# Will this change to a Trainium2 kernel pass its check?

The kernel runs 3 model parts in a row (siglip, confl, internlm) on the 8 cores of one Trainium2 chip. It is written with Tile and Bass and kept as a source tree under src/, which a build step joins into one file. The check builds it, runs it in the instruction-level simulator with the race detector on, and compares the outputs with a reference. The source before the change passes.

## The change

~~~diff
--- a/src/common/plan.py
+++ b/src/common/plan.py
@@ -50,7 +50,7 @@
                 ("cw_pw1", BF, 128, 2, 8, 128), ("cw_pw2", BF, 128, 1, 1024), ("cw_f2up", BF, 128, 8, 512), ("cw_f2down", BF, 128, 4, 1024))
     yield chain(128480, 144864, ("iw_qkv", BF, 128, 16, 512))
     yield chain(144864, 153056, ("v1", BF, 128, 32, 128))
-    yield chain(175584, SLAB, ("kTc", BF, 128, 128, 128), ("ics", BF, 128, 2, 64))
+    yield chain(175584, SLAB, ("kTc", BF, 128, 128, 128), ("ics", BF, 128, 3, 64))
     yield chain(191968, 208352, ("rowT", BF, 1, 1920), ("sg_qkv", BF, 128, 3, 9, 144))
 def tables():
     for part in (constants, owner, exchange, scratch, weights):
--- a/src/internlm/qkv.py
+++ b/src/internlm/qkv.py
@@ -29,33 +29,35 @@
         x = t.matmul(a.f32(0), hI[:, c % 8, :], a["iw_qkv"][:, c, :], start=c == 0, stop=c == K - 1)
         c == 11 and hook()
     x.then_inc(s.il_pe, 1)
-def rotate(nc, a, s, stream):
+def angles(nc, a, stream):
+    nc.vector.wait_ge(*stream.at(plan.ICOS))
+    nc.vector.wait_ge(*stream.at(plan.ISIN))
+    nc.vector.tensor_scalar(a["ics"][:, 2, :], a["ics"][:, 1, :], -1.0, None, ALU.mult)
+def rotate(nc, a, s):
     t, v, ps = nc.tensor, nc.vector, a.f32(0)
-    v.wait_ge(*stream.at(plan.ICOS))
-    v.wait_ge(*stream.at(plan.ISIN))
     v.wait_ge(s.il_pe, 2)
     qk = ps[:, 0:384].rearrange("p (n z e) -> p n z e", n=3, z=2)
-    cos, sin = (a["ics"][:, i, :].unsqueeze(1).broadcast_to([128, 3, 64]) for i in range(2))
-    t1, t2, rot = (a[n][:, :].rearrange("p (n z e) -> p n z e", n=3, z=2) for n in ("it1", "it2", "rot"))
+    cos = a["ics"][:, 0, :].unsqueeze(1).broadcast_to([128, 6, 64])
+    t1, t2 = a["it1"], a["it2"]
+    v.tensor_tensor(t1[:, :].rearrange("p (n e) -> p n e", n=6), ps[:, 0:384].rearrange("p (n e) -> p n e", n=6), cos, ALU.mult)
     for z in range(2):
-        v.tensor_tensor(t1[:, :, z, :], qk[:, :, z, :], cos, ALU.mult)
-        v.tensor_tensor(t2[:, :, z, :], qk[:, :, 1 - z, :], sin, ALU.mult)
+        sin = a["ics"][:, 2 - z, :].unsqueeze(1).broadcast_to([128, 3, 64])
+        v.tensor_tensor(t2[:, :].rearrange("p (n z e) -> p n z e", n=3, z=2)[:, :, z, :], qk[:, :, 1 - z, :], sin, ALU.mult)
     v.drain()
-    for z in range(2):
-        v.tensor_tensor(rot[:, :, z, :], t1[:, :, z, :], t2[:, :, z, :], ALU.add if z else ALU.subtract)
-    v.drain()
-    v.tensor_copy(a["qb"][:, :], a["rot"][:, 0:256]).then_inc(s.il_dve, 1)
+    v.tensor_tensor(a["qb"][:, :], t1[:, 0:256], t2[:, 0:256], ALU.add).then_inc(s.il_dve, 1)
     t.wait_ge(s.il_dve, 3)
     pt = a.b16(1, 256)
     for g in range(2):
         x = t.transpose(pt[:, g * 128 : g * 128 + 128], a["qb"][:, g * 128 : g * 128 + 128], a["ident"][:, :])
     x.then_inc(s.il_pe, 1)
+    v.tensor_tensor(a["rot"][:, 256:384], t1[:, 256:384], t2[:, 256:384], ALU.add)
     v.tensor_copy(a["vN"][:, :], ps[:, 384:512])
+    v.wait_ge(s.il_pe, 3)
+    v.tensor_copy(a["qI"][:, :, :], pt.rearrange("p (g b) -> p b g", g=2)).then_inc(s.il_dve, 1)
+    v.drain()
     k = a["rot"][:, 256:384].unsqueeze(1).broadcast_to([128, 2, 128])
-    prod = a["it1"][:, 0:256].rearrange("p (g e) -> p g e", g=2)
-    v.tensor_tensor(prod, a["rot"][:, 0:256].rearrange("p (g e) -> p g e", g=2), k, ALU.mult)
-    v.wait_ge(s.il_pe, 3)
+    prod = t1[:, 0:256].rearrange("p (g e) -> p g e", g=2)
+    v.tensor_tensor(prod, a["qb"][:, :].rearrange("p (g e) -> p g e", g=2), k, ALU.mult)
     v.drain()
-    v.tensor_copy(a["qI"][:, :, :], pt.rearrange("p (g b) -> p b g", g=2)).then_inc(s.il_dve, 1)
     v.tensor_reduce(a["snew"][:, :], prod, AX.X, ALU.add)
 
--- a/src/schedule.py
+++ b/src/schedule.py
@@ -50,7 +50,7 @@
     tables.expand(nc, a, s, stream, a["taps"])
     cqkv.clear(nc, a, s)
     sff.down(nc, a, s, stream, 0, {})
-    sff.up(nc, a, s, stream, 1, up_bias, {2: lambda: take(0), 4: lambda: go(0, 1, 0)})
+    sff.up(nc, a, s, stream, 1, up_bias, {3: lambda: take(0), 4: lambda: go(0, 1, 0)})
     sff.down(nc, a, s, stream, 1, {1: lambda: out(0, 1)})
     table(nc, a, ACT.Silu, 1)
     tables.turn(nc, a, s)
@@ -87,6 +87,7 @@
     iqkv.fold(nc, a, s, stream, C("ilm_g0"), 0)
     conv.taps(nc, a, s)
     iqkv.fold(nc, a, s, stream, C("ilm_g1"), 1)
+    iqkv.angles(nc, a, stream)
     for c in (3, 4):
         keys.chunk(nc, a, s, stream, c, (2, 3))
     conv.norm(nc, a, s, C1)
@@ -125,7 +126,7 @@
     iqkv.project(nc, a, s, 6, got)
     table(nc, a, ACT.Exp, 5)
     own.average(nc, a, s, 0, 5)
-    iqkv.rotate(nc, a, s, stream)
+    iqkv.rotate(nc, a, s)
     chain.final(nc, a, s, 0, 5)
     nc.gpsimd.wait_ge(s.y_dve, 4)
     outputs.send(nc, s, full[1], a["y1_0"][:, :], 0, s.yout1)
~~~

## Review

The change enlarges "ics" from 2 to 3 rows in src/common/plan.py, adds iqkv.angles, rewrites rotate and moves take(0) from slot 2 to slot 3. Question for this read: where does the memory plan place "ics", "kTc" and their neighbours, and what does chain check?

~~~text
$ cat -n src/common/plan.py | sed -n '1,80p'
1	from concourse import mybir
2	BF, F = mybir.dt.bfloat16, mybir.dt.float32
3	SLAB = 208896
4	def chain(o, end, *items):
5	    out = {}
6	    for name, dtype, *shape in items:
7	        n = 4 if dtype == F else 2
8	        for s in shape[1:]:
9	            n *= s
10	        out[name] = (o, shape, dtype)
11	        o += -(-n // 32) * 32
12	    assert o <= end, (items[0][0], o, end)
13	    return out
14	def constants():
15	    yield chain(0, 2176, ("ident", BF, 128, 128), ("sel", BF, 128, 2, 32), ("gsum", F, 128, 128), ("selg", BF, 4, 128),
16	                ("perm", BF, 128, 128), ("fold", F, 128, 32), ("ident32", F, 128, 128), ("junk", F, 128, 8))
17	    yield chain(2176, 11072, ("biasA", BF, 128, 9), ("gainA", F, 128, 9), ("colC", BF, 128, 96), ("vecS", F, 128, 64),
18	                ("vecC", F, 128, 96), ("taps", F, 128, 15), ("brow", BF, 4, 8, 288), ("qkvb", F, 128, 6), ("biasL", BF, 128, 4, 256))
19	def owner():
20	    both = lambda name, dtype, n: ((name + "0", dtype, 128, n), (name + "1", dtype, 128, n))
21	    yield chain(11072, 22528, ("xown", F, 128, 2, 288), *both("xn", BF, 288), *both("tmp", F, 288), ("normO", BF, 128, 2, 256),
22	                *both("hsend", BF, 288), ("st", F, 128, 2, 6), ("mv", F, 128, 2, 2), ("tot", F, 128, 2, 4), ("nw", F, 128, 2, 2, 4),
23	                *both("y0_", BF, 288), *both("y1_", BF, 256), ("y2", BF, 128, 256))
24	def exchange():
25	    both = lambda name, *shape: ((name + "0", BF, *shape), (name + "1", BF, *shape))
26	    yield chain(22528, 55296, *both("hall", 128, 8, 288), *both("part", 128, 2, 1152), *both("recv", 128, 2, 1152), *both("hid", 128, 5, 256))
27	    yield chain(22528, 50176, ("h1", BF, 128, 9, 512), ("xnat", BF, 128, 4, 1152), ("xn1_0", BF, 128, 1152), ("xn1_1", BF, 128, 1152),
28	                ("st1", F, 128, 4, 3, 6), ("mv1", F, 128, 4, 2), ("nx1", F, 128, 2, 2), ("nw1", F, 128, 2, 2, 2), ("x64", BF, 64, 1152))
29	    yield chain(50176, 55296, ("y2all", BF, 128, 8, 256))
30	def scratch():
31	    yield chain(55296, 67776, ("qT", BF, 128, 2, 512), ("kT", BF, 128, 2, 512), ("V", BF, 128, 4, 144), ("P", BF, 128, 3, 512),
32	                ("PT", BF, 128, 2, 512), ("mixT", BF, 128, 2, 512), ("sm", F, 128, 4, 4))
33	    yield chain(55296, 67776, ("rowS", BF, 1, 5632))
34	    yield chain(67776, 86272, ("cs", BF, 128, 2, 4, 32), ("cexp", BF, 128, 8, 128), ("cosT", BF, 128, 512), ("sinT", BF, 128, 512),
35	                ("swap", BF, 128, 128), ("diag", BF, 128, 15, 128), ("uT", BF, 128, 526), ("qraw", BF, 128, 512), ("kraw", BF, 128, 512),
36	                ("vraw", BF, 128, 2, 256), ("rt", F, 128, 2, 256), ("sig", F, 128, 2, 256), ("cst", F, 128, 4, 6), ("cmv", F, 128, 4, 2),
37	                ("csq", F, 128, 2, 4), ("ctot", F, 128, 2, 4), ("cstall", F, 128, 8, 8), ("cn", BF, 128, 4, 128))
38	    yield chain(68288, 70336, ("inverse", BF, 128, 3, 128))
39	    yield chain(77536, 86272, ("rowL", BF, 4, 10, 256))
40	    yield chain(67776, 86272, ("hI", BF, 128, 8, 128), ("it1", F, 128, 384), ("it2", F, 128, 384), ("rot", F, 128, 384), ("vN", BF, 128, 128),
41	                ("snew", F, 128, 2), ("qb", BF, 128, 256), ("qI", BF, 128, 128, 2), ("sT", F, 128, 256), ("im", F, 128, 4), ("isum", F, 128, 8),
42	                ("iP", F, 128, 2, 128), ("iPb", BF, 128, 2, 128), ("idiag", BF, 128, 2, 128), ("iPT", BF, 128, 128, 2), ("mixI", BF, 128, 256))
43	def weights():
44	    yield chain(86272, 94464, ("normS", BF, 128, 4, 288), ("normL", BF, 128, 8, 256))
45	    yield chain(94880, 128480, ("sw_qkv", BF, 128, 3, 9, 144), ("sw_o", BF, 128, 2, 1152), ("sw_up", BF, 128, 9, 538), ("sw_down", BF, 128, 5, 1152))
46	    yield chain(94464, 102656, ("v0", BF, 128, 32, 128))
47	    yield chain(102656, 110848, ("iw_o", BF, 128, 2, 2048))
48	    yield chain(112096, 128480, ("v2", BF, 128, 32, 128), ("v3", BF, 128, 32, 128))
49	    yield chain(128480, 175584, ("cw_f1up", BF, 128, 8, 512), ("cw_f1down", BF, 128, 4, 1024), ("cw_qkv", BF, 128, 3, 8, 128), ("cw_o", BF, 128, 1, 1024),
50	                ("cw_pw1", BF, 128, 2, 8, 128), ("cw_pw2", BF, 128, 1, 1024), ("cw_f2up", BF, 128, 8, 512), ("cw_f2down", BF, 128, 4, 1024))
51	    yield chain(128480, 144864, ("iw_qkv", BF, 128, 16, 512))
52	    yield chain(144864, 153056, ("v1", BF, 128, 32, 128))
53	    yield chain(175584, SLAB, ("kTc", BF, 128, 128, 128), ("ics", BF, 128, 2, 64))
54	    yield chain(191968, 208352, ("rowT", BF, 1, 1920), ("sg_qkv", BF, 128, 3, 9, 144))
55	def tables():
56	    for part in (constants, owner, exchange, scratch, weights):
57	        yield from part()
~~~

By line 53, "kTc" fills 128*128*2 = 32768 bytes from 175584 to 208352, so "ics" with 3*64*2 = 384 bytes ends at 208736, below SLAB 208896 (line 3). Question for this read: what surrounds the moved take(0) in src/schedule.py?

~~~text
$ cat -n src/schedule.py | sed -n '1,80p'
1	from concourse import mybir
2	from src import prologue
3	from src.common import outputs, own, plan, vectors
4	from src.common.arena import Arena
5	from src.common.sems import Sems
6	from src.common.stream import Stream
7	from src.common.warm import table, warm
8	from src.confl import attn, chain, conv, ff, tables
9	from src.confl import plan as cplan
10	from src.confl import qkv as cqkv
11	from src.internlm import keys, mix, scores, spread
12	from src.internlm import plan as iplan
13	from src.internlm import qkv as iqkv
14	from src.siglip import attn as sattn
15	from src.siglip import chain as schain
16	from src.siglip import ff as sff
17	from src.siglip import start
18	ACT = mybir.ActivationFunctionType
19	BF = mybir.dt.bfloat16
20	TAIL = """junk hI it1 it2 rot vN snew qb qI sT im isum iP iPb idiag iPT hall1 ident ident32 ics iw_qkv kTc xown
21	recv0 sel st mv tot nw tmp0 normO gsum y1_0 y1_1"""
22	LAST = "vN idiag iPT v0 v1 v2 v3 mixI iw_o part0 recv0 perm y1_1 sel y2 y2all"
23	LATER = "y2 y2all mixI y1_0 hI it1 it2 rot vN snew qb qI sT im isum iP iPb idiag iPT".split()
24	def blocks(nc, a, s, stream, vs, vc, vt, full):
25	    S, C = (lambda n: a["vecS"][:, vs.col[n] :]), (lambda n: a["vecC"][:, vc.col[n] :])
26	    C1 = lambda n: C(n)[:, 0:1]
27	    key = lambda c: keys.chunk(nc, a, s, stream, c, (4, 7))
28	    got = lambda h, k, factor: chain.collect(nc, a, s, h, k, factor)
29	    take = lambda h: chain.handover(nc, a, s, h, 1, 288)
30	    go = lambda h, k, n: chain.settle(nc, a, s, h, k, n)
31	    out = lambda h, k: own.launch(nc, a, s, h, k, 256)
32	    def finish():
33	        vectors.keep(nc, a.f32(7, vs.w), a["vecS"][:, 0 : vs.w], (s.vec_pe, 2), s.vec_dve)
34	        for eng in (nc.scalar, nc.vector, nc.tensor):
35	            eng.wait_ge(s.vec_dve, 1)
36	    start.run(nc, a, s, stream, S("b_q"), finish)
37	    sattn.run(nc, a, s, stream)
38	    table(nc, a, ACT.Gelu_apprx_tanh, 0)
39	    schain.collect(nc, a, s, 0)
40	    schain.settle(nc, a, s, 0)
41	    own.launch(nc, a, s, 0, 0, 288)
42	    nc.tensor.wait_ge(s.at_x, 4)
43	    tables.norms(nc, a, s, stream)
44	    nc.vector.wait_ge(s.tab_act, 11)
45	    nc.tensor.wait_ge(s.tab_act, 11)
46	    schain.collect(nc, a, s, 1)
47	    up_bias = a["vecS"][:, vs.col["b_up"] : vs.col["b_up"] + 4], S("b_up_t")
48	    sff.up(nc, a, s, stream, 0, up_bias, {0: lambda: schain.settle(nc, a, s, 1), 1: lambda: own.launch(nc, a, s, 1, 0, 288)})
49	    prologue.columns(nc, a, s, vt, vc)
50	    tables.expand(nc, a, s, stream, a["taps"])
51	    cqkv.clear(nc, a, s)
52	    sff.down(nc, a, s, stream, 0, {})
53	    sff.up(nc, a, s, stream, 1, up_bias, {2: lambda: take(0), 4: lambda: go(0, 1, 0)})
54	    sff.down(nc, a, s, stream, 1, {1: lambda: out(0, 1)})
55	    table(nc, a, ACT.Silu, 1)
56	    tables.turn(nc, a, s)
57	    up1 = lambda h, hooks: ff.up(nc, a, s, stream, h, "f1", 10 + 4 * h, 2, C("b_f1up"), cplan.F1UP, hooks)
58	    down1 = lambda h, hooks: ff.down(nc, a, s, stream, h, "f1", 10 + 4 * h, (24 + 4 * h, 18 + 4 * h, 6), cplan.F1DOWN, hooks)
59	    up1(0, {2: lambda: take(1), 3: lambda: go(1, 1, 0)})
60	    down1(0, {0: lambda: out(1, 1)})
61	    nc.tensor.wait_ge(s.tab_dve, 3)
62	    key(0)
63	    up1(1, {1: lambda: got(0, 2, 0.5), 2: lambda: go(0, 2, 1), 3: lambda: own.launch(nc, a, s, 0, 2, 256, False)})
64	    down1(1, {})
65	    cqkv.project(nc, a, s, stream, 0, 3, (26, 6), C1, {1: lambda: got(1, 2, 0.5), 2: lambda: go(1, 2, 1)})
66	    out(1, 2)
67	    cqkv.rotate(nc, a, s, 0)
68	    cqkv.project(nc, a, s, stream, 1, 3, (26, 6), C1)
69	    table(nc, a, ACT.Exp, 2)
70	    cqkv.rotate(nc, a, s, 1)
71	    for h in range(2):
72	        outputs.send(nc, s, full[0], a[f"y0_{h}"][:, :], h, s.yout0)
73	    attn.run(nc, a, s, stream, 8, 4, (32, 26, 6))
74	    table(nc, a, ACT.Sigmoid, 3)
75	    for h in range(2):
76	        got(h, 3, 1.0)
77	        go(h, 3, 2)
78	        out(h, 3)
79	    key(1)
80	    nc.tensor.wait_ge(s.dn_act, 30)
~~~

Line 53 of src/schedule.py holds the take(0) that moves. The lines did not show iqkv.fold or iqkv.rotate. Question: what stands around them after line 80?

~~~text
$ cat -n src/schedule.py | sed -n '80,159p'
80	    nc.tensor.wait_ge(s.dn_act, 30)
81	    nc.tensor.wait_ge(s.dn_dve, 10)
82	    conv.glu(nc, a, s, stream, 0, 4, C1)
83	    key(2)
84	    conv.glu(nc, a, s, stream, 1, 4, C1)
85	    table(nc, a, ACT.Silu, 4)
86	    nc.tensor.wait_ge(s.kt_act, 6)
87	    iqkv.fold(nc, a, s, stream, C("ilm_g0"), 0)
88	    conv.taps(nc, a, s)
89	    iqkv.fold(nc, a, s, stream, C("ilm_g1"), 1)
90	    for c in (3, 4):
91	        keys.chunk(nc, a, s, stream, c, (2, 3))
92	    conv.norm(nc, a, s, C1)
93	    nc.tensor.wait_ge(s.kt_act, 10)
94	    for j, h in enumerate((1, 0)):
95	        conv.project(nc, a, s, stream, h, (40 + 4 * j, 30 + 2 * j, 10 + 2 * j), {})
96	    nc.tensor.wait_ge(s.cv_dve, 4)
97	    for h in (1, 0):
98	        got(h, 4, 1.0)
99	        go(h, 4, 3)
100	        out(h, 4)
101	        key(6 - h)
102	    up2 = lambda j, h, hooks: ff.up(nc, a, s, stream, h, "f2", 18 + 4 * j, 5, C("b_f2up"), cplan.F2UP, hooks)
103	    down2 = lambda j, h, hooks, later=None: ff.down(nc, a, s, stream, h, "f2", 18 + 4 * j, (48 + 4 * j, 34 + 4 * j, 14), cplan.F2DOWN, hooks, later)
104	    up2(0, 1, {})
105	    down2(0, 1, {})
106	    up2(1, 0, {3: lambda: got(1, 5, 0.5)})
107	    def last_norm():
108	        own.average(nc, a, s, 1, 5)
109	        chain.final(nc, a, s, 1, 5)
110	        spread.square(nc, a, s)
111	    def last_spread():
112	        spread.average(nc, a, s, 11)
113	        spread.normalize(nc, a, s)
114	    rest = []
115	    down2(1, 0, {0: last_norm, 2: last_spread}, rest)
116	    spread.launch(nc, a, s)
117	    nc.gpsimd.wait_ge(s.gat[1], 96)
118	    for send in rest:
119	        send()
120	    key(7)
121	    warm(nc, a, 7, 0)
122	def tail(nc, a, s, stream, full):
123	    got = lambda: chain.collect(nc, a, s, 0, 5, 0.5)
124	    outputs.send(nc, s, full[1], a["y1_1"][:, :], 1, s.yout1)
125	    iqkv.project(nc, a, s, 6, got)
126	    table(nc, a, ACT.Exp, 5)
127	    own.average(nc, a, s, 0, 5)
128	    iqkv.rotate(nc, a, s, stream)
129	    chain.final(nc, a, s, 0, 5)
130	    nc.gpsimd.wait_ge(s.y_dve, 4)
131	    outputs.send(nc, s, full[1], a["y1_0"][:, :], 0, s.yout1)
132	    scores.cached(nc, a, s)
133	    scores.softmax(nc, a, s)
134	def run(tc, ins, outs):
135	    nc = tc.nc
136	    ins = {n: t[(slice(None),) * len(t.shape)] for n, t in ins.items()}
137	    a = Arena(nc, plan.SLAB)
138	    for table in plan.tables():
139	        a.place(table)
140	    s, stream = Sems(tc), Stream(tc)
141	    vs, vc, vt = vectors.Vectors(), vectors.Columns(), vectors.Vectors()
142	    full = [nc.dram_tensor(f"full{i}", list(o.shape), BF) for i, o in enumerate(outs[0:2])]
143	    with tc.tile_critical(name="blocks", done={(s.fin, 1): a.listed(None, range(8), LATER) + [full[0][:, :]]}):
144	        prologue.first(nc, a, s, stream, ins, vs, vc, vt)
145	        prologue.later(nc, a, s, stream, ins)
146	        blocks(nc, a, s, stream, vs, vc, vt, full)
147	        for sem, n in ((s.gat[1], 96), (s.y_dve, 3), (s.yout0, 16 * 8), (s.il_dve, 1), (s.dn_act, 42), (s.dn_dve, 14), (s.up_act, 26)):
148	            nc.sync.wait_ge(sem, n)
149	        for load in range(iplan.ISIN, iplan.ISIN + 4):
150	            nc.sync.wait_ge(*stream.at(load))
151	        nc.sync.nop().then_inc(s.fin, 1)
152	    outputs.store(nc.sync, outs[0], full[0])
153	    with tc.tile_critical(name="tail", done={(s.fin1, 1): a.listed(TAIL, (0, 1, 2, 3, 4, 5)) + [full[1][:, :]]}):
154	        tail(nc, a, s, stream, full)
155	        for sem, n in ((s.il_dve, 7), (s.yout1, 16 * 8)):
156	            nc.sync.wait_ge(sem, n)
157	        nc.sync.nop().then_inc(s.fin1, 1)
158	    outputs.store(nc.sync, outs[1], full[1])
159	    with tc.tile_critical(name="last", done={(s.fin2, 1): a.listed(LAST, (0, 1, 2, 3, 5, 6))}):
~~~

Lines 87 to 91 place the new angles after fold 1 and before key chunks 3 and 4; line 128 calls rotate in the block "tail". Question: what does src/internlm/qkv.py wait on, drain and increment in fold, project and rotate?

~~~text
$ cat -n src/internlm/qkv.py | sed -n '1,62p'
1	from concourse import mybir
2	from src.common import tokens
3	from src.common.exchange import ARRIVE
4	from src.internlm import plan
5	from src.internlm.config import K
6	ALU = mybir.AluOpType
7	AX = mybir.AxisListType
8	def fold(nc, a, s, stream, gains, t):
9	    v = nc.vector
10	    for i in range(3):
11	        v.wait_ge(*stream.at(plan.W + 2 * i + t))
12	    for c in range(8):
13	        w = a["iw_qkv"][:, 8 * t + c, :]
14	        x = v.tensor_scalar(w, w, gains[:, c : c + 1], None, ALU.mult)
15	    x.then_inc(s.il_fold, 1)
16	def project(nc, a, s, arrived, hook):
17	    t, v, hI = nc.tensor, nc.vector, a["hI"]
18	    v.wait_ge(s.gat[1], ARRIVE * arrived)
19	    nc.scalar.wait_ge(s.gat[1], ARRIVE * arrived)
20	    for half, eng, sem in ((0, v, s.il_dve), (1, nc.scalar, s.il_act)):
21	        for c in range(4 * half, 4 * half + 4):
22	            out, src = hI[:, c, :].rearrange("p (r i) -> p r i", r=8), tokens.tile(a["hall1"], c, 1)
23	            x = eng.copy(out, src) if half else eng.tensor_copy(out, src)
24	        x.then_inc(sem, 1)
25	    t.wait_ge(s.il_dve, 2)
26	    t.wait_ge(s.il_act, 1)
27	    t.wait_ge(s.il_fold, 2)
28	    for c in range(K):
29	        x = t.matmul(a.f32(0), hI[:, c % 8, :], a["iw_qkv"][:, c, :], start=c == 0, stop=c == K - 1)
30	        c == 11 and hook()
31	    x.then_inc(s.il_pe, 1)
32	def rotate(nc, a, s, stream):
33	    t, v, ps = nc.tensor, nc.vector, a.f32(0)
34	    v.wait_ge(*stream.at(plan.ICOS))
35	    v.wait_ge(*stream.at(plan.ISIN))
36	    v.wait_ge(s.il_pe, 2)
37	    qk = ps[:, 0:384].rearrange("p (n z e) -> p n z e", n=3, z=2)
38	    cos, sin = (a["ics"][:, i, :].unsqueeze(1).broadcast_to([128, 3, 64]) for i in range(2))
39	    t1, t2, rot = (a[n][:, :].rearrange("p (n z e) -> p n z e", n=3, z=2) for n in ("it1", "it2", "rot"))
40	    for z in range(2):
41	        v.tensor_tensor(t1[:, :, z, :], qk[:, :, z, :], cos, ALU.mult)
42	        v.tensor_tensor(t2[:, :, z, :], qk[:, :, 1 - z, :], sin, ALU.mult)
43	    v.drain()
44	    for z in range(2):
45	        v.tensor_tensor(rot[:, :, z, :], t1[:, :, z, :], t2[:, :, z, :], ALU.add if z else ALU.subtract)
46	    v.drain()
47	    v.tensor_copy(a["qb"][:, :], a["rot"][:, 0:256]).then_inc(s.il_dve, 1)
48	    t.wait_ge(s.il_dve, 3)
49	    pt = a.b16(1, 256)
50	    for g in range(2):
51	        x = t.transpose(pt[:, g * 128 : g * 128 + 128], a["qb"][:, g * 128 : g * 128 + 128], a["ident"][:, :])
52	    x.then_inc(s.il_pe, 1)
53	    v.tensor_copy(a["vN"][:, :], ps[:, 384:512])
54	    k = a["rot"][:, 256:384].unsqueeze(1).broadcast_to([128, 2, 128])
55	    prod = a["it1"][:, 0:256].rearrange("p (g e) -> p g e", g=2)
56	    v.tensor_tensor(prod, a["rot"][:, 0:256].rearrange("p (g e) -> p g e", g=2), k, ALU.mult)
57	    v.wait_ge(s.il_pe, 3)
58	    v.drain()
59	    v.tensor_copy(a["qI"][:, :, :], pt.rearrange("p (g b) -> p b g", g=2)).then_inc(s.il_dve, 1)
60	    v.tensor_reduce(a["snew"][:, :], prod, AX.X, ALU.add)
~~~

Lines 32 to 60 show that the qI increment came after the drain at line 58; in the change no drain stands between the vN copy of ps and it. Hazards so far: vN and ps readers at il_dve 4, the earlier wait for ICOS and ISIN, the moved take(0). Question: where are the ICOS and ISIN loads issued?

~~~text
$ cat -n src/internlm/plan.py | sed -n '1,60p'
1	KEYS = 43
2	W = KEYS + 8
3	WO, ICOS, ISIN = range(W + 6, W + 9)
4	VALS = (KEYS - 1, W + 9, W + 10, W + 11)
5	KB, VB = 16, 32
6	def vectors(vec, ins):
7	    for t in range(2):
8	        vec.add(f"ilm_g{t}", ins["internlm_g_a"][1024 * t : 1024 * t + 1024], 8)
9	def keys(nc, a, stream, ins, chunks):
10	    src = ins["internlm_k_past"].rearrange("b k s e -> s (b k) e")
11	    for c in chunks:
12	        stream.load(nc.sync, KEYS + c, a["kTc"][:, KB * c : KB * c + KB, :], src[:, KB * c : KB * c + KB, :])
13	def values(nc, a, stream, ins, c):
14	    src = ins["internlm_v_past"].rearrange("b k s e -> s (b k) e")
15	    stream.load(nc.sync, VALS[c], a[f"v{c}"][:, :, :], src[:, VB * c : VB * c + VB, :])
16	def weights(nc, a, stream, ins):
17	    lo, i = 0, W
18	    for n in ("w_q", "w_k", "w_v"):
19	        w = ins[f"internlm_{n}"]
20	        for t in range(2):
21	            out = a["iw_qkv"][:, 8 * t : 8 * t + 8, lo : lo + w.shape[1]]
22	            stream.load(nc.sync, i, out, w[1024 * t : 1024 * t + 1024, :].rearrange("(p c) n -> p c n", c=8))
23	            i += 1
24	        lo += w.shape[1]
25	def last(nc, a, stream, ins):
26	    stream.load(nc.sync, WO, a["iw_o"][:, :, :], ins["internlm_w_o"].rearrange("(g p) n -> p g n", p=128))
27	    for i, n in ((ICOS, "cos"), (ISIN, "sin")):
28	        stream.load(nc.sync, i, a["ics"][:, i - ICOS, :], ins[f"internlm_{n}"].broadcast_to([128, 64]))
~~~

Lines 25 to 28 of src/internlm/plan.py load "iw_o", then cos, then sin on nc.sync in function last. Stream.load itself is unread. Question: does Stream.load wait on anything, and what does at return?

~~~text
$ grep -rnE . src/common/stream.py
1:RING = 16
2:class Stream:
3:    def __init__(self, tc):
4:        self.ring = [tc.alloc_semaphore(f"load{i}") for i in range(RING)]
5:    def at(self, i):
6:        return self.ring[i % RING], 16 * (i // RING + 1)
7:    def load(self, eng, i, out, in_):
8:        if i >= RING:
9:            eng.wait_ge(self.ring[i % RING], 16 * (i // RING))
10:        eng.dma_start(out=out, in_=in_).then_inc(self.ring[i % RING], 16)
~~~

Stream.load waits for load i-16 only: ISIN is 51+8 = 59, ring 11, count 64. The lines of src/internlm/plan.py did not show the caller of last. Question: which waits that bear on "ics" do the full lines of src/prologue.py hold?

~~~text
$ cat -n src/prologue.py | sed -n '1,70p'
1	from src.common import consts, vectors
2	from src.confl import plan as cplan
3	from src.internlm import plan as iplan
4	from src.siglip import entry, qkv
5	from src.siglip import plan as splan
6	def first(nc, a, s, stream, ins, vs, vc, vt):
7	    splan.vectors(vs, ins)
8	    vectors.load(nc.scalar, vs, a["rowS"], s.vec_in)
9	    splan.load(nc, a, stream, ins)
10	    consts.make(nc, a, s)
11	    nc.sync.wait_ge(*stream.at(splan.WV))
12	    splan.load_rest(nc, a, s, stream, ins)
13	    pid = nc.sync.partition_id()
14	    cplan.load(nc, a, stream, ins, pid)
15	    cplan.vectors(vc, vt, ins, pid)
16	    iplan.vectors(vc, ins)
17	    vectors.load(nc.sync, vt, a["rowT"], s.vec_in3)
18	    vectors.load_columns(nc.sync, vc, a["colC"], s.vec_in2)
19	    nc.tensor.wait_ge(s.con_dve, 1)
20	    ps, loaded = a.f32(7, vs.w), (s.vec_in, 16 * len(vs.loads))
21	    vectors.columns(nc, a, vs, a["rowS"], ps, loaded, s.vec_pe, slice(0, 18))
22	    nc.scalar.wait_ge(s.vec_pe, 1)
23	    nc.scalar.copy(a["biasA"][:, :], ps[:, 0:9])
24	    nc.scalar.copy(a["gainA"][:, :], ps[:, 9:18]).then_inc(s.col_act, 1)
25	    qkv.clear(nc, a, s)
26	    entry.residual_load(nc, a, s, ins, nc.gpsimd.partition_id())
27	    nc.tensor.wait_ge(s.col_act, 1)
28	    vectors.columns(nc, a, vs, a["rowS"], ps, loaded, s.vec_pe, slice(18, None))
29	def later(nc, a, s, stream, ins):
30	    nc.sync.wait_ge(s.v_pe, 4)
31	    iplan.values(nc, a, stream, ins, 0)
32	    nc.sync.wait_ge(s.vec_pe, 3)
33	    nc.sync.wait_ge(s.up_pe, 1)
34	    iplan.keys(nc, a, stream, ins, range(6))
35	    nc.sync.wait_ge(s.gat[1], 48)
36	    iplan.keys(nc, a, stream, ins, range(6, 8))
37	    iplan.weights(nc, a, stream, ins)
38	    iplan.last(nc, a, stream, ins)
39	    nc.sync.wait_ge(s.dn_pe, 40)
40	    nc.sync.wait_ge(s.conv, 16)
41	    iplan.values(nc, a, stream, ins, 1)
42	    nc.sync.wait_ge(s.gat[0], 80)
43	    iplan.values(nc, a, stream, ins, 2)
44	    iplan.values(nc, a, stream, ins, 3)
45	def columns(nc, a, s, vt, vc):
46	    vectors.columns(nc, a, vt, a["rowT"], a.f32(4, 15), (s.vec_in3, 16), s.vec_pe)
47	    vectors.keep(nc, a.f32(4, 15), a["taps"][:, :], (s.vec_pe, 3), s.vec_dve)
48	    vectors.keep(nc, a["colC"][:, 0 : vc.w], a["vecC"][:, 0 : vc.w], (s.vec_in2, 16 * len(vc.loads)), s.vec_dve)
49	    for eng in (nc.scalar, nc.vector):
50	        eng.wait_ge(s.vec_dve, 3)
~~~

Loads 57 to 59 follow the weights in src/prologue.py lines 37 and 38 with no sync wait but those inside Stream.load; fold waits for the weights. Next hazard is take(0). The lines of src/schedule.py showed take as chain.handover(h, 1, 288) and go as chain.settle. Question: which banks, tiles and counts do handover and settle of src/confl/chain.py use?

~~~text
$ cat -n src/confl/chain.py | sed -n '1,70p'
1	from src.common import own
2	from src.confl.config import EPS, W
3	MOVES = ((0, 0, 256, 0, 0), (1, 0, 32, 0, 256), (1, 32, 224, 1, 0), (2, 0, 64, 1, 224), (2, 64, 192, 2, 0), (3, 0, 96, 2, 192), (3, 96, 160, 3, 0))
4	def collect(nc, a, s, h, k, factor):
5	    own.total(nc, a, s, h, k, W)
6	    own.update(nc, a, s, h, k, W, factor)
7	def handover(nc, a, s, h, k, Ws):
8	    v, t, x, y, ps = nc.vector, nc.tensor, a["xown"][:, h, :], a[f"y0_{h}"], a.f32(own.BANK + h, Ws)
9	    own.total(nc, a, s, h, k, Ws)
10	    v.drain()
11	    v.wait_ge(s.own_pe[h], 2 * k + 1)
12	    v.tensor_tensor(y[:, :], ps, x[:, 0:Ws], own.ALU.add).then_inc(s.y_dve, 1)
13	    t.wait_ge(s.y_dve, h + 1)
14	    for g, lo, n, src, first in MOVES:
15	        i = t.matmul(ps[32 * g : 32 * g + 32, lo : lo + n], a["ident"][:, 32 * src : 32 * src + 32], y[:, first : first + n], start=True, stop=True, skip_group_check=True)
16	    i.then_inc(s.hand_pe, 1)
17	    v.wait_ge(s.hand_pe, h + 1)
18	    v.tensor_copy(x[:, 0:W], ps[:, 0:W])
19	    v.drain()
20	    own.rows(nc, a, s, h, W)
21	def norm(a, n):
22	    return (a["normL"][:, 2 * n, :], a["normL"][:, 2 * n + 1, :]) if n < 4 else (a["normO"][:, 0, :], a["normO"][:, 1, :])
23	def settle(nc, a, s, h, k, n):
24	    own.average(nc, a, s, h, k)
25	    own.normalize(nc, a, s, h, k, W, EPS, *norm(a, n))
26	    own.prepare(nc, a, h, a["biasL"][:, n, :], (0.5, 1.0, 1.0, 0.5)[n])
27	def final(nc, a, s, h, k):
28	    v, x, tmp, (gain, bias) = nc.vector, a["xown"][:, h, 0:W], a[f"tmp{h}"][:, 0:W], norm(a, 4)
29	    mean, r = own.moments(nc, a, s, h, k, EPS)
30	    v.scalar_tensor_tensor(tmp, x, mean, gain, own.ALU.subtract, own.ALU.mult)
31	    v.drain()
32	    v.scalar_tensor_tensor(a[f"y1_{h}"][:, :], tmp, r, bias, own.ALU.mult, own.ALU.add).then_inc(s.y_dve, 1)
~~~

The lines of src/confl/chain.py showed handover running own.total, own.rows and settle running own.average, whose bodies are still unread. Question: which engines, banks and own_pe counts do these use in src/common/own.py?

~~~text
$ cat -n src/common/own.py | sed -n '1,80p'
1	from concourse import mybir
2	from src.common import exchange
3	from src.common.exchange import ARRIVE
4	from src.common.rsqrt import rsqrt
5	ALU = mybir.AluOpType
6	BANK = 5
7	def total(nc, a, s, h, k, W):
8	    t, ps, recv, sel = nc.tensor, a.f32(BANK + h, W), a[f"recv{h}"], a["sel"]
9	    t.wait_ge(s.own_dve[h], 2 * k)
10	    for u in range(2):
11	        t.wait_ge(s.sct[h][u], ARRIVE * (k + 1))
12	        for g in range(4):
13	            i = t.matmul(ps[32 * g : 32 * g + 32, :], sel[:, u, :], recv[:, u, g * W : g * W + W], start=u == 0, stop=u == 1, skip_group_check=True)
14	    i.then_inc(s.own_pe[h], 1)
15	def prepare(nc, a, h, bias, factor=1.0):
16	    x = a["xown"][:, h, 0 : bias.shape[1]]
17	    nc.vector.scalar_tensor_tensor(x, bias, factor, x, ALU.mult, ALU.add)
18	def update(nc, a, s, h, k, W, factor=1.0):
19	    v, x = nc.vector, a["xown"][:, h, 0:W]
20	    v.drain()
21	    v.wait_ge(s.own_pe[h], 2 * k + 1)
22	    v.scalar_tensor_tensor(x, a.f32(BANK + h, W), factor, x, ALU.mult, ALU.add)
23	    v.drain()
24	    rows(nc, a, s, h, W)
25	def rows(nc, a, s, h, W):
26	    v, st, mv = nc.vector, a["st"][:, h, :], a["mv"][:, h, :]
27	    v.bn_stats(st, a["xown"][:, h, 0:W])
28	    v.drain()
29	    v.bn_aggr(mv, st)
30	    v.drain()
31	    v.scalar_tensor_tensor(mv[:, 1:2], mv[:, 0:1], mv[:, 0:1], mv[:, 1:2], ALU.mult, ALU.add).then_inc(s.own_dve[h], 1)
32	def average(nc, a, s, h, k):
33	    nc.tensor.wait_ge(s.own_dve[h], 2 * k + 1)
34	    nc.tensor.matmul(a.f32(BANK + h, 2), a["gsum"][:, :], a["mv"][:, h, :], start=True, stop=True).then_inc(s.own_pe[h], 1)
35	def moments(nc, a, s, h, k, eps):
36	    v, ps, tot = nc.vector, a.f32(BANK + h, 2), a["tot"][:, h, :]
37	    v.wait_ge(s.own_pe[h], 2 * k + 2)
38	    v.tensor_scalar(tot[:, 1:2], ps[:, 1:2], eps, None, ALU.add)
39	    v.drain()
40	    v.scalar_tensor_tensor(tot[:, 2:3], ps[:, 0:1], ps[:, 0:1], tot[:, 1:2], ALU.mult, ALU.subtract)
41	    return ps[:, 0:1], rsqrt(v, tot[:, 2:3], a["nw"][:, h, :, 0:1])
42	def normalize(nc, a, s, h, k, W, eps, gain, bias):
43	    v, xn, tmp, K = nc.vector, a[f"xn{h}"][:, 0:W], a[f"tmp{h}"][:, 0:W], W // 32
44	    mean, r = moments(nc, a, s, h, k, eps)
45	    v.scalar_tensor_tensor(tmp, a["xown"][:, h, 0:W], mean, gain, ALU.subtract, ALU.mult)
46	    v.drain()
47	    v.scalar_tensor_tensor(xn, tmp, r, bias, ALU.mult, ALU.add)
48	    v.drain()
49	    v.transpose(a[f"hsend{h}"][:, 0:W].rearrange("p (c t) -> p c t", c=K), xn.rearrange("p (q c) -> p c q", c=K)).then_inc(s.own_dve[h], 1)
50	def launch(nc, a, s, h, k, W, hold=True):
51	    nc.gpsimd.wait_ge(s.own_dve[h], 2 * k + 2)
52	    exchange.gather(nc, s, a[f"hall{h}"][:, :, 0:W], a[f"hsend{h}"][:, 0:W], s.gat[h])
53	    if hold:
54	        nc.gpsimd.wait_ge(s.gat[h], ARRIVE * (k + 1))
~~~

take uses BANK 5. The order after il_dve 4 is still open. Question: which banks and tiles does src/internlm/scores.py read and write once il_dve reaches 4, and what does it await before reading "snew"?

~~~text
$ cat -n src/internlm/scores.py | sed -n '1,60p'
1	from concourse import mybir
2	from src.internlm.config import B, SCALE
3	ALU = mybir.AluOpType
4	ACT = mybir.ActivationFunctionType
5	AX = mybir.AxisListType
6	def cached(nc, a, s):
7	    t, ps = nc.tensor, a.f32(2, 256)
8	    out = ps.rearrange("p (g b) -> p b g", g=2)
9	    t.wait_ge(s.il_dve, 4)
10	    t.wait_ge(s.kt_act, 16)
11	    for b in range(B):
12	        x = t.matmul(out[:, b, :], a["kTc"][:, b, :], a["qI"][:, b, :], start=b == 0, stop=b == B - 1, skip_group_check=True)
13	    x.then_inc(s.il_pe, 1)
14	    nc.scalar.wait_ge(s.il_pe, 4)
15	    nc.scalar.copy(a["sT"][:, :], ps).then_inc(s.il_act, 1)
16	    t.wait_ge(s.il_act, 2)
17	    for g in range(2):
18	        x = t.transpose(a.f32(3, 256)[:, g * 128 : g * 128 + 128], a["sT"][:, g * 128 : g * 128 + 128], a["ident32"][:, :])
19	    x.then_inc(s.il_pe, 1)
20	def softmax(nc, a, s):
21	    v, sc = a.f32(3, 256).rearrange("p (g s) -> p g s", g=2), nc.scalar
22	    d, m, sn, t = nc.vector, a["im"], a["snew"], a["isum"]
23	    d.wait_ge(s.il_pe, 5)
24	    d.tensor_reduce(m[:, 0:2], v, AX.X, ALU.max)
25	    d.drain()
26	    d.tensor_tensor(m[:, 0:2], m[:, 0:2], sn[:, 0:2], ALU.max)
27	    d.drain()
28	    d.tensor_scalar(m[:, 2:4], m[:, 0:2], -SCALE, None, ALU.mult).then_inc(s.il_dve, 1)
29	    sc.wait_ge(s.il_dve, 5)
30	    for g in range(2):
31	        sc.activation(a["iP"][:, g, :], v[:, g, :], ACT.Exp, bias=m[:, 2 + g : 3 + g], scale=SCALE, accum_out=t[:, g : g + 1])
32	        x = sc.activation(t[:, 2 + g : 3 + g], sn[:, g : g + 1], ACT.Exp, bias=m[:, 2 + g : 3 + g], scale=SCALE)
33	    x.then_inc(s.il_act, 1)
34	    d.wait_ge(s.il_act, 3)
35	    d.tensor_tensor(t[:, 4:6], t[:, 0:2], t[:, 2:4], ALU.add)
36	    d.drain()
37	    d.reciprocal(t[:, 6:8], t[:, 4:6])
38	    d.drain()
39	    for g in range(2):
40	        d.tensor_scalar(a["iPb"][:, g, :], a["iP"][:, g, :], t[:, 6 + g : 7 + g], None, ALU.mult)
41	        x = d.tensor_scalar(a["idiag"][:, g, :], a["ident"][:, :], t[:, 2 + g : 3 + g], t[:, 6 + g : 7 + g], ALU.mult, ALU.mult)
42	    x.then_inc(s.il_dve, 1)
43	    nc.tensor.wait_ge(s.il_dve, 6)
44	    pt = a.b16(4, 256)
45	    for g in range(2):
46	        x = nc.tensor.transpose(pt[:, g * 128 : g * 128 + 128], a["iPb"][:, g, :], a["ident"][:, :])
47	    x.then_inc(s.il_pe, 1)
48	    d.wait_ge(s.il_pe, 6)
49	    d.tensor_copy(a["iPT"][:, :, :], pt.rearrange("p (g b) -> p b g", g=2)).then_inc(s.il_dve, 1)
~~~

scores.py uses banks 2, 3 and 4 after il_dve 4, not bank 0, and reads "snew" after il_pe 5 and a drain at line 25. Question: which bank does "vN" feed in src/internlm/mix.py, and does any line there read "rot" or "ics"?

~~~text
$ cat -n src/internlm/mix.py | sed -n '1,46p'
1	from src.common import exchange
2	from src.common.exchange import ARRIVE
3	from src.internlm import plan
4	from src.internlm.config import B
5	def values(nc, a, s, stream):
6	    t, ps = nc.tensor, a.f32(5, 256)
7	    out = ps.rearrange("p (g b) -> p b g", g=2)
8	    t.matmul(ps, a["vN"][:, :], a["idiag"][:, :, :].rearrange("p g b -> p (g b)"), start=True, stop=False, skip_group_check=True)
9	    t.wait_ge(s.il_dve, 7)
10	    for b in range(B):
11	        part, c = divmod(b, plan.VB)
12	        if c == 0:
13	            t.wait_ge(*stream.at(plan.VALS[part]))
14	        x = t.matmul(out[:, b, :], a[f"v{part}"][:, c, :], a["iPT"][:, b, :], start=False, stop=b == B - 1, skip_group_check=True)
15	    x.then_inc(s.il_pe, 1)
16	    nc.vector.wait_ge(s.il_pe, 7)
17	    nc.vector.tensor_copy(a["mixI"][:, :], ps).then_inc(s.il_dve, 1)
18	def project(nc, a, s, stream):
19	    t, part = nc.tensor, flat(a["part0"])
20	    t.wait_ge(*stream.at(plan.WO))
21	    t.wait_ge(s.il_dve, 8)
22	    for n, bank in enumerate((0, 1, 2, 3)):
23	        for g in range(2):
24	            x = t.matmul(a.f32(bank), a["mixI"][:, g * 128 : g * 128 + 128], a["iw_o"][:, g, n * 512 : n * 512 + 512], start=g == 0, stop=g == 1)
25	        x.then_inc(s.il_pe, 1)
26	        eng, sem = ((nc.scalar, s.il_act), (nc.vector, s.il_dve))[n % 2]
27	        eng.wait_ge(s.il_pe, 8 + n)
28	        (eng.tensor_copy if n % 2 else eng.copy)(part[:, n * 512 : n * 512 + 512], a.f32(bank)).then_inc(sem, 1)
29	    nc.gpsimd.wait_ge(s.il_act, 5)
30	    nc.gpsimd.wait_ge(s.il_dve, 10)
31	    exchange.scatter(nc, s, flat(a["recv0"]).unsqueeze(1), part.unsqueeze(1), s.sct[0][0])
32	def flat(t):
33	    return t.rearrange("p u f -> p (u f)")[:, 0:2048]
34	def collect(nc, a, s, arrived):
35	    t, ps, recv = nc.tensor, a.f32(6, 256), flat(a["recv0"])
36	    t.matmul(ps, a["perm"][:, :], a["y1_1"][:, :], start=True, stop=False, skip_group_check=True)
37	    t.wait_ge(s.sct[0][0], ARRIVE * arrived)
38	    for z in range(2):
39	        for g in range(4):
40	            x = t.matmul(ps[32 * g : 32 * g + 32, :], a["sel"][:, z, :], recv[:, (2 * g + z) * 256 : (2 * g + z) * 256 + 256], start=False, stop=z == 1, skip_group_check=True)
41	    x.then_inc(s.il_pe, 1)
42	    nc.vector.wait_ge(s.il_pe, 12)
43	    nc.vector.tensor_copy(a["y2"][:, :], ps).then_inc(s.il_dve, 1)
44	    nc.gpsimd.wait_ge(s.il_dve, 11)
~~~

mix.py reads vN after the il_dve 6 wait at scores.py line 43, with softmax drains before it, and its printed lines name neither "rot" nor "ics". For the wait in angles, load 57 needs load 57-16 = 41. Question: which engine issues load 41, and where, in src/confl/plan.py?

~~~text
$ cat -n src/confl/plan.py | sed -n '1,60p'
1	from concourse import bass
2	(F1UP, F1DOWN, WQ, WK, WV, WO, COS, SIN, B_F1, B_O, PW1U, PW1G, PW2, B_PW2, F2UP, F2DOWN, B_F2, NORMS) = range(15, 33)
3	ROW = {"b_f1down": (B_F1, 4), "b_o": (B_O, 5), "b_pw2": (B_PW2, 6), "b_f2down": (B_F2, 7)}
4	NORM = ("f1", "a", "c", "f2", "out")
5	def vectors(vec, row, ins, pid):
6	    g = lambda n: ins[f"confl_{n}"]
7	    for n in ("b_f1up", "b_f2up"):
8	        vec.add(n, g(n), 4)
9	    for n in ("b_q", "b_k", "b_v", "g_dw", "b_dw"):
10	        vec.add(n, g(n))
11	    for i, n in enumerate(("b_u", "b_gate")):
12	        vec.add(n, g("b_pw1")[bass.ds(pid * 128 + 1024 * i, 128)])
13	    row.add("taps", g("taps").rearrange("j c -> (j c)"), 1, 15)
14	def rows(w, k):
15	    return w.rearrange("(p c) n -> p c n", c=k)
16	def load(nc, a, stream, ins, pid):
17	    g = lambda n: ins[f"confl_{n}"]
18	    put = lambda i, out, in_: stream.load(nc.sync, i, out, in_)
19	    row = lambda n: put(ROW[n][0], a["brow"][:, ROW[n][1], 0:256], g(n).rearrange("(g w) -> g w", g=4))
20	    put(F1UP, a["cw_f1up"][:, :, :], rows(g("w_f1up"), 8))
21	    put(F1DOWN, a["cw_f1down"][:, :, :], rows(g("w_f1down"), 4))
22	    for i, n in enumerate("qkv"):
23	        put(WQ + i, a["cw_qkv"][:, i, :, :], rows(g(f"w_{n}"), 8))
24	    put(WO, a["cw_o"][:, :, :], rows(g("w_o"), 1))
25	    for i, n in enumerate(("cos", "sin")):
26	        put(COS + i, a["cs"][:, i, :, :], g(n).rearrange("(p t) e -> p t e", t=4))
27	    row("b_f1down")
28	    row("b_o")
29	    for i in range(2):
30	        put(PW1U + i, a["cw_pw1"][:, i, :, :], rows(g("w_pw1"), 8)[:, :, bass.ds(pid * 128 + 1024 * i, 128)])
31	    put(PW2, a["cw_pw2"][:, :, :], rows(g("w_pw2"), 1))
32	    row("b_pw2")
33	    put(F2UP, a["cw_f2up"][:, :, :], rows(g("w_f2up"), 8))
34	    put(F2DOWN, a["cw_f2down"][:, :, :], rows(g("w_f2down"), 4))
35	    row("b_f2down")
36	    for i, n in enumerate(NORM):
37	        for j in range(2):
38	            put(NORMS + 2 * i + j, a["rowL"][:, 2 * i + j, :], g(("g_", "b_")[j] + n).rearrange("(g w) -> g w", g=4))
~~~

Between angles and rotate the drain of own.update is known from own.py line 20. The rounding in "qb" and the comparison's tolerance stay open. Question: does the changed kernel pass the check?

## Verdict

1. The change adds "ics" row 2 holding -sin, waits for ICOS and ISIN in blocks, reorders rotate, and moves take(0) to hook 3.
2. Memory: plan.py line 53 gives 175584+32768+384 = 208736, below SLAB 208896; line 54 is bounded by 208352.
3. Deadlock: fold already waits for the weights; prologue.py lines 37 and 38 issue loads 57 to 59 next with only Stream.load's waits on loads 41 to 43, issued earlier on nc.sync. The dn_pe and conv waits come afterwards.
4. The -sin write and its read in rotate are both vector work, with the drain of own.py line 20 between.
5. take(0): own uses BANK 5, and on the tensor engine take still precedes go.
6. The qI increment loses its drain. Its reader, scores.py, uses banks 2, 3 and 4; "vN" is read after il_dve 6, behind softmax drains; bank 0 is rewritten after il_dve 8.
7. Signs match: z=0 uses -sin, z=1 uses sin. Drains separate t1, t2, rot, prod and snew.
8. The risk that weighs most is step 6, which closes. Open: q rounded to bf16 for snew, tolerance unread; likely small.

Forecast: passes.

## The check

~~~text
tile_stack_siglip_confl_internlm.py: 41 modules, 1417 lines
Relative error of output 0 in the simulator: 3.649e-03
Relative error of output 1 in the simulator: 4.975e-03
Relative error of output 2 in the simulator: 6.440e-03
1 passed
~~~

## What the pass rests on

The check answered that the kernel passes, with output 2 at 6.440e-03, so the rounding of q did not make it fail. The two products in rotate now feed the sum into "qb" with one drain between. Question: what are the exact lines from angles to the end of rotate in the changed file?

~~~text
$ cat -n src/internlm/qkv.py | sed -n '28,64p'
28	    for c in range(K):
29	        x = t.matmul(a.f32(0), hI[:, c % 8, :], a["iw_qkv"][:, c, :], start=c == 0, stop=c == K - 1)
30	        c == 11 and hook()
31	    x.then_inc(s.il_pe, 1)
32	def angles(nc, a, stream):
33	    nc.vector.wait_ge(*stream.at(plan.ICOS))
34	    nc.vector.wait_ge(*stream.at(plan.ISIN))
35	    nc.vector.tensor_scalar(a["ics"][:, 2, :], a["ics"][:, 1, :], -1.0, None, ALU.mult)
36	def rotate(nc, a, s):
37	    t, v, ps = nc.tensor, nc.vector, a.f32(0)
38	    v.wait_ge(s.il_pe, 2)
39	    qk = ps[:, 0:384].rearrange("p (n z e) -> p n z e", n=3, z=2)
40	    cos = a["ics"][:, 0, :].unsqueeze(1).broadcast_to([128, 6, 64])
41	    t1, t2 = a["it1"], a["it2"]
42	    v.tensor_tensor(t1[:, :].rearrange("p (n e) -> p n e", n=6), ps[:, 0:384].rearrange("p (n e) -> p n e", n=6), cos, ALU.mult)
43	    for z in range(2):
44	        sin = a["ics"][:, 2 - z, :].unsqueeze(1).broadcast_to([128, 3, 64])
45	        v.tensor_tensor(t2[:, :].rearrange("p (n z e) -> p n z e", n=3, z=2)[:, :, z, :], qk[:, :, 1 - z, :], sin, ALU.mult)
46	    v.drain()
47	    v.tensor_tensor(a["qb"][:, :], t1[:, 0:256], t2[:, 0:256], ALU.add).then_inc(s.il_dve, 1)
48	    t.wait_ge(s.il_dve, 3)
49	    pt = a.b16(1, 256)
50	    for g in range(2):
51	        x = t.transpose(pt[:, g * 128 : g * 128 + 128], a["qb"][:, g * 128 : g * 128 + 128], a["ident"][:, :])
52	    x.then_inc(s.il_pe, 1)
53	    v.tensor_tensor(a["rot"][:, 256:384], t1[:, 256:384], t2[:, 256:384], ALU.add)
54	    v.tensor_copy(a["vN"][:, :], ps[:, 384:512])
55	    v.wait_ge(s.il_pe, 3)
56	    v.tensor_copy(a["qI"][:, :, :], pt.rearrange("p (g b) -> p b g", g=2)).then_inc(s.il_dve, 1)
57	    v.drain()
58	    k = a["rot"][:, 256:384].unsqueeze(1).broadcast_to([128, 2, 128])
59	    prod = t1[:, 0:256].rearrange("p (g e) -> p g e", g=2)
60	    v.tensor_tensor(prod, a["qb"][:, :].rearrange("p (g e) -> p g e", g=2), k, ALU.mult)
61	    v.drain()
62	    v.tensor_reduce(a["snew"][:, :], prod, AX.X, ALU.add)
~~~

The lines show one drain, line 46, between the three products of lines 42 and 45 and the sum into "qb" at line 47; the later drain at line 57 cannot cover it. Question: without line 46, does the race detector report the read of it1 or it2?

The drain at line 46 of src/internlm/qkv.py completes the vector writes of it1 (line 42) and it2 (line 45) before the sums of lines 47 and 53 read them. Lines 42 to 47 hold no semaphore wait on those writes. The rewritten rotate folds the subtraction into the signed sine, and this one drain stands between those products and the sums from which "qb" and "rot" are filled. Without it, the sum at line 47 may read products still in the vector pipeline, and the race detector should stop the run.

~~~diff
--- a/src/internlm/qkv.py
+++ b/src/internlm/qkv.py
@@ -43,7 +43,6 @@
     for z in range(2):
         sin = a["ics"][:, 2 - z, :].unsqueeze(1).broadcast_to([128, 3, 64])
         v.tensor_tensor(t2[:, :].rearrange("p (n z e) -> p n z e", n=3, z=2)[:, :, z, :], qk[:, :, 1 - z, :], sin, ALU.mult)
-    v.drain()
     v.tensor_tensor(a["qb"][:, :], t1[:, 0:256], t2[:, 0:256], ALU.add).then_inc(s.il_dve, 1)
     t.wait_ge(s.il_dve, 3)
     pt = a.b16(1, 256)
~~~

Likely a data race: a RaceCondition in the simulator, on the vector engine, between the read at the "qb" sum and the unfinished write of it1 or it2. The build itself likely succeeds.

~~~text
tile_stack_siglip_confl_internlm.py: 41 modules, 1416 lines
E   concourse.bass_interp.WorkerRaceCondition: Worker process crashed during simulation: 1 (exit code 1), 2 (exit code 1), 3 (exit code 1), 4 (exit code 1), 5 (exit code 1), 6 (exit code 1), 7 (exit code 1), 8 (exit code 1)
E   Worker 1 raised bass_rust.RaceCondition: Single-core race (core 0)
E   READ(timed_kernel/it1_175) without proper synchronization with prior op WRITE(timed_kernel/it1_175) which is DVE instruction #415, but this READ is only synchronized with DVE instructions through #413.
E   Prior Instruction I-3292 : DVE TensorTensor wait:S[il_pe]>=2 out=[dt.float32@timed_kernel/it1_175_set:[[384, 128], [1, 384]]] in=[dt.float32@bank0_set:[[512, 128], [1, 384]], dt.bfloat16@timed_kernel/ics_211_set:[[192, 128], [0, 6], [1, 64]]] op=AluOpType.mult  layer=timed_kernel
E   Current Instruction I-3295 : DVE TensorTensor out=[dt.bfloat16@timed_kernel/qb_180_set:[[256, 128], [1, 256]]] in=[dt.float32@timed_kernel/it1_175_set:[[384, 128], [1, 256]], dt.float32@timed_kernel/it2_176_set:[[384, 128], [1, 256]]] op=AluOpType.add  update:S[il_dve]++1 layer=timed_kernel
E   Prior WRITE AP: PhysicalAccessPattern(ap=[[384, 128], [1, 384]], offset=0, dtype=dt.float32, dynamic_ap_info=None, memref='timed_kernel/it1_175', memsetref='timed_kernel/it1_175_set', shape_register=None, bass_ap=None)
E   Current READ AP: PhysicalAccessPattern(ap=[[384, 128], [1, 256]], offset=0, dtype=dt.float32, dynamic_ap_info=None, memref='timed_kernel/it1_175', memsetref='timed_kernel/it1_175_set', shape_register=None, bass_ap=None)
E   Shadow view of prior WRITE:1804
E   Shadow view of current READ:1811
E   Prior Instruction Traceback:
E     File "test_sim_stack_siglip_confl_internlm.py", line 1161, in test_tile_stack_siglip_confl_internlm
E       _rtest()
E     File "test_sim_stack_siglip_confl_internlm.py", line 867, in test_tile_stack_siglip_confl_internlm
E       _ret = tile_stack_siglip_confl_internlm_kernel(tc, ins, outs)
E     File "src/main.py:6, in tile_stack_siglip_confl_internlm_kernel
E       schedule__run(tc, ins, outs)
E     File "src/schedule.py:155, in schedule__run
E       schedule__tail(nc, a, s, stream, full)
E     File "src/schedule.py:129, in schedule__tail
E       internlm_qkv__rotate(nc, a, s)
E     File "src/internlm/qkv.py:42, in internlm_qkv__rotate
E       v.tensor_tensor(t1[:, :].rearrange("p (n e) -> p n e", n=6), ps[:, 0:384].rearrange("p (n e) -> p n e", n=6), cos, internlm_qkv__ALU.mult)
E   Current Instruction Traceback:
E     File "test_sim_stack_siglip_confl_internlm.py", line 1161, in test_tile_stack_siglip_confl_internlm
E       _rtest()
E     File "test_sim_stack_siglip_confl_internlm.py", line 867, in test_tile_stack_siglip_confl_internlm
E       _ret = tile_stack_siglip_confl_internlm_kernel(tc, ins, outs)
E     File "src/main.py:6, in tile_stack_siglip_confl_internlm_kernel
E       schedule__run(tc, ins, outs)
E     File "src/schedule.py:155, in schedule__run
E       schedule__tail(nc, a, s, stream, full)
E     File "src/schedule.py:129, in schedule__tail
E       internlm_qkv__rotate(nc, a, s)
E     File "src/internlm/qkv.py:46, in internlm_qkv__rotate
E       v.tensor_tensor(a["qb"][:, :], t1[:, 0:256], t2[:, 0:256], internlm_qkv__ALU.add).then_inc(s.il_dve, 1)
E   caused by RuntimeError: in instruction I-3295: OpDebugInfo(OpDebugInfoData { op_name: None, tensorizer_id: None, filename: Some("tile_stack_siglip_confl_internlm.py"), lineno: Some(1133), bass_funcname: Some("internlm_qkv__rotate"), kernel_name: Some("test_tile_stack_siglip_confl_internlm:timed_kernel"), 
E   (The other workers' errors are in this exception's `raised`, and on stderr.)
1 failed
~~~

## Why

In src/internlm/qkv.py the changed rotate writes products to it1 (line 42) and it2 (line 45) on the vector engine, and the drain at line 46 stands before line 47 sums them into "qb". The changed kernel passed. With that drain alone removed, worker 1 raised a RaceCondition: the sum's read of it1 was synchronized only through DVE instruction #413, while the write was #415. The READ and the prior WRITE in the message name it1. The runs do not isolate the waits in angles, the drain at line 57, the moved take(0) or the rounding of q into "qb".

In rotate, both before the change and in the version that passed, a drain stood between the products in it1 and it2 and the additions or subtractions reading them; without it, the changed version raced on it1.

Read before the verdict: src/common/plan.py:1-80, src/schedule.py:1-80, src/schedule.py:80-159, src/internlm/qkv.py:1-62, src/internlm/plan.py:1-60, src/prologue.py:1-70, src/confl/chain.py:1-70, src/common/own.py:1-80, src/internlm/scores.py:1-60, src/internlm/mix.py:1-46, src/confl/plan.py:1-60.
